# Will this change to a Trainium2 kernel pass its check?

The kernel runs 3 model parts in a row (internlm, longf, tinymoe) on the 8 cores of one Trainium2 chip. It is written with Tile and Bass and kept as a source tree under src/, which a build step joins into one file. The check builds it, runs it in the instruction-level simulator with the race detector on, and compares the outputs with a reference. The source before the change passes.

## The change

~~~diff
--- a/src/internlm/config.py
+++ b/src/internlm/config.py
@@ -13,7 +13,12 @@
 CHUNKS = 2
 ANGLE_PARTS = (range(1), range(1, TILES))
 READ = 768
-FAR = WIDTH - READ
-OWN = TILES * ROWS
-BANK = 512
+NEAR_COLUMNS = READ // 8
+FAR_COLUMNS = (WIDTH - READ) // 8
+BOTH = FAR_COLUMNS + NEAR_COLUMNS
+PACK = TILES * FAR_COLUMNS + NEAR_COLUMNS
+OWN = (TILES - 1) * ROWS
+BANK_OWNERS = 3
+def spot(i):
+    return slice(BOTH + (i - 1) * FAR_COLUMNS, BOTH + i * FAR_COLUMNS) if i else slice(0, BOTH)
 
--- a/src/internlm/loads.py
+++ b/src/internlm/loads.py
@@ -1,7 +1,7 @@
 import concourse.bass as bass
 from src.common.stream import Load
 from src.common.types import P
-from src.internlm.config import ANGLE_PARTS, CHUNKS, ROWS, STEPS, TILES, WEIGHTS
+from src.internlm.config import ANGLE_PARTS, CHUNKS, READ, ROWS, STEPS, TILES, WEIGHTS
 def projection_loads(k, plan, c, weights):
     size = STEPS // CHUNKS
     for w in weights:
@@ -26,7 +26,7 @@
     yield from x[3:]
 def output_loads(k, plan, core):
     yield Load(plan.w_o, plan.w_o[:], k.ins["internlm_w_o"][:, :].rearrange("(g p) n -> p g n", p=P))
-    for i in range(TILES):
-        mine = plan.x_rows[i * ROWS : (i + 1) * ROWS, :]
-        yield Load(plan.x_rows, mine, k.ins["internlm_x"][bass.ds(core * ROWS + i * P, ROWS), :])
+    for i in range(1, TILES):
+        mine = plan.x_rows[(i - 1) * ROWS : i * ROWS, :]
+        yield Load(plan.x_rows, mine, k.ins["internlm_x"][bass.ds(core * ROWS + i * P, ROWS), 0:READ])
 
--- a/src/internlm/output.py
+++ b/src/internlm/output.py
@@ -1,64 +1,64 @@
 from src.common import rows
 from src.common.evac import copy
 from src.common.first import on_first
+from src.common.norms import add_parts
 from src.common.pe import chain
-from src.common.types import CORES, ENGINE, F32, P
-from src.internlm.config import BANK, FAR, OWN, QUERIES, READ, ROWS, TILES, WIDTH
-NEAR = rows.columns(0, READ, READ // 2)
-def share(k, banks, plan, i, columns, out, engine):
+from src.common.types import ALU, CORES, ENGINE, F32, P
+from src.internlm.config import BANK_OWNERS, BOTH, FAR_COLUMNS, NEAR_COLUMNS, OWN, QUERIES, READ, ROWS, TILES, spot
+HALVES = rows.columns(0, READ, READ // 2)
+FAR, FIRST = slice(0, FAR_COLUMNS), slice(FAR_COLUMNS, BOTH)
+def share(k, banks, plan, i, columns):
     bank = banks.take("share", [P, columns.stop - columns.start], F32)
     chain(k.nc, bank[:], [(plan.mixed[i][:, g, :], plan.w_o[:, g, columns]) for g in range(QUERIES)])
-    copy(k.nc, engine, out, bank[:])
-def sums(k, banks, plan, tiles, columns, landings, out, engine):
-    count = len(tiles) * ROWS
-    bank = banks.take("sums", [count, columns.stop - columns.start], F32)
-    mine = k.consts.ident[:OWN, tiles[0] * ROWS : tiles[0] * ROWS + count]
-    shares = [(k.consts.owners(n, len(tiles)), landing) for n, landing in enumerate(landings)]
-    chain(k.nc, bank[:], [(mine, plan.x_rows[:, columns]), *shares])
-    copy(k.nc, engine, out, bank[:])
+    return bank[:]
 def near_part(k, link, plan, i):
     part = plan.near_part.take()
-    for columns, engine in zip(NEAR, ("act", "dve")):
-        share(k, k.parts, plan, i, columns, part[:, columns], engine)
+    for columns, engine in zip(HALVES, ("act", "dve")):
+        copy(k.nc, engine, part[:, columns], share(k, k.parts, plan, i, columns))
     rows.scatter(link, plan.near_parts[i][:], part[:])
 def near_sum(k, link, plan, i):
-    for columns, engine in zip(NEAR, ("act", "dve")):
-        sums(k, k.flips, plan, [i], columns, [plan.near_parts[i][:, columns]], plan.y_rows[i][:, columns], engine)
+    mine = k.consts.ident[:OWN, (i - 1) * ROWS : i * ROWS]
+    for columns, engine in zip(HALVES, ("act", "dve")):
+        bank = k.flips.take("sums", [ROWS, READ // 2], F32)
+        pairs = [(mine, plan.x_rows[:, columns]), (k.consts.owners(), plan.near_parts[i][:, columns])]
+        chain(k.nc, bank[:], pairs)
+        copy(k.nc, engine, plan.y_rows[i][:, columns], bank[:])
     rows.gather(link, plan.y_near[i][:], plan.y_rows[i][:])
-def first_far(i):
-    return READ if i else 0
-def far_part(k, link, plan, i):
-    first, part = first_far(i), plan.far_part.take()
-    for n, columns in enumerate(rows.columns(first, WIDTH, BANK)):
-        out = part[:, columns.start - first : columns.stop - first]
-        share(k, k.parts, plan, i, columns, out, ("act", "dve")[n % 2])
-    rows.scatter(link, plan.far_parts[i][:], part[:, : WIDTH - first])
-def far_sum(k, plan):
-    tiles = range(TILES)
-    for n, columns in enumerate(rows.columns(READ, WIDTH, BANK)):
-        landings = [plan.far_parts[i][:, columns.start - first_far(i) : columns.stop - first_far(i)] for i in tiles]
-        out = plan.y_far[:, columns.start - READ : columns.stop - READ]
-        sums(k, k.far, plan, tiles, columns, landings, out, ("act", "dve")[n % 2])
-    for columns, engine in zip(NEAR, ("act", "dve")):
-        sums(k, k.far, plan, [0], columns, [plan.far_parts[0][:, columns]], plan.y_first[:, columns], engine)
+def by_owners(columns, width, count):
+    for first in range(0, CORES, count):
+        owners = slice(first, min(first + count, CORES))
+        yield owners, slice(columns + owners.start * width, columns + owners.stop * width)
+def far_part(k, link, plan, i, engines=("act", "dve")):
+    part, n = plan.far_part.take(), 0
+    part = part[:] if i == 0 else part[:, :, FAR]
+    for width, first, count, mine in ((FAR_COLUMNS, READ, BANK_OWNERS, FAR), (NEAR_COLUMNS, 0, CORES // 2, FIRST))[: 2 if i == 0 else 1]:
+        for owners, columns in by_owners(first, width, count):
+            bank = share(k, k.parts, plan, i, columns)
+            copy(k.nc, engines[n % len(engines)], part[:, owners, mine], bank.rearrange("t (s c) -> t s c", c=width))
+            n += 1
+    link.scatter(plan.far_parts[i][:], part, "R t S c -> S t R c")
+def far_sum(k, plan, i):
+    out = plan.y_far[:, spot(i)]
+    add_parts(k.nc, out, plan.far_parts[i][:])
+    k.nc.vector.tensor_tensor(out, out, plan.x_far[:, spot(i)], ALU.add)
 def send_far(link, plan):
-    pairs = [(lambda rank: plan.far[rank, :, :], plan.y_far[:]), (lambda rank: plan.first[rank, :, :], plan.y_first[:])]
-    plan.landed = link.to_first([plan.far[:, :, :], plan.first[:, :, :]], pairs)
+    plan.landed = link.to_first([plan.far[:, :, :]], [(lambda rank: plan.far[rank, :, :], plan.y_far[:])])
 def store_near(k, plan, tiles):
     def store():
         for i in tiles:
             k.nc.sync.dma_start(out=k.outs[0][i * P : (i + 1) * P, 0:READ], in_=plan.y_near[i][:])
     on_first(k.tc, store)
 def store_far(k, link, plan):
-    out, queue = k.outs[0], k.nc.sync
-    def put(i, columns, own, others):
-        tile = out[i * P : (i + 1) * P, columns]
-        queue.dma_start(out=tile[0:ROWS, :], in_=own)
-        queue.dma_start(out=tile[ROWS:, :].rearrange("(r t) c -> r t c", t=ROWS), in_=others)
+    out, far = k.outs[0], plan.far[1:, :, :].rearrange("r p c -> p r c")
+    def others(rows, first, width):
+        return rows[:, first + width : first + CORES * width].rearrange("t (r c) -> t r c", c=width)
     def store():
+        queue = k.nc.sync
         for i in range(TILES):
-            mine = slice(i * ROWS, (i + 1) * ROWS)
-            put(i, slice(READ, WIDTH), plan.y_far[mine, :], plan.far[1:, mine, :])
-        put(0, slice(0, READ), plan.y_first[:], plan.first[1:, :, :])
+            tile = out[i * P : (i + 1) * P, :]
+            at = spot(i).start
+            for first, width, at in ((READ, FAR_COLUMNS, at), (0, NEAR_COLUMNS, at + FAR_COLUMNS))[: 1 if i else 2]:
+                queue.dma_start(out=tile[:, first : first + width], in_=plan.y_far[:, at : at + width])
+                queue.dma_start(out=others(tile, first, width), in_=far[:, :, at : at + width])
     link.collect([plan.landed], store, ENGINE.SP)
 
--- a/src/internlm/plan.py
+++ b/src/internlm/plan.py
@@ -1,33 +1,48 @@
 from src.common.arena import A, B, C, D, Ring
 from src.common.memory import GATHERED, WORK, WORK_END, X_OWN, Y_ALL
 from src.common.types import BF16, CORES, F32, P
-from src.internlm.config import ANGLE_PARTS, CHUNKS, FAR, HEAD, OWN, QUERIES, READ, ROWS, STEPS, TILES, TURNED, WEIGHTS, WIDTH
+from src.internlm.config import (
+    ANGLE_PARTS,
+    BOTH,
+    CHUNKS,
+    FAR_COLUMNS,
+    HEAD,
+    OWN,
+    PACK,
+    QUERIES,
+    READ,
+    ROWS,
+    STEPS,
+    TILES,
+    TURNED,
+    WEIGHTS,
+    WIDTH,
+)
 class Plan:
     def __init__(self, k):
         a = k.arena
         tiles = range(TILES)
-        self.x = [a.sbuf("x", [P, WIDTH], BF16, C + 4096 * i, "load-attn1") for i in tiles]
+        self.x = [a.sbuf("x", [P, WIDTH], BF16, C + 4096 * i, "load-attn2" if i == TILES - 1 else "load-attn1") for i in tiles]
         s, self.w = k.area(C + 20_480, C + 36_864), [[None] * len(WEIGHTS) for _ in range(CHUNKS)]
         for w in (1, 2, 0):
             for c in range(CHUNKS):
                 name, width = WEIGHTS[w]
-                self.w[c][w] = s.take(name, [P, STEPS // CHUNKS, width], BF16, "load-attn1" if w else "load-attn2")
+                self.w[c][w] = s.take(name, [P, STEPS // CHUNKS, width], BF16, "load-attn2")
         self.xT = Ring(a, "xT", [P, STEPS, P], BF16, A, 2, "attn1")
         s = k.area(GATHERED, D + 36_864)
         self.near_parts = {i: s.take("near_parts", [P, READ], BF16, "load-attn2") for i in tiles if i}
-        self.far_parts = [s.take("far_parts", [P, FAR if i else WIDTH], BF16, "load-crit2") for i in tiles]
+        self.far_parts = [s.take("far_parts", [P, CORES, FAR_COLUMNS if i else BOTH], BF16, "load-crit2") for i in tiles]
         self.w_o = s.take("w_o", [P, QUERIES, WIDTH], BF16, "load-crit2")
         s = k.area(Y_ALL, Y_ALL + 20_480)
         self.y_near = {i: s.take("y_near", [P, READ], BF16, "load-attn2") for i in tiles if i}
         self.y_rows = {i: s.take("y_rows", [ROWS, READ], BF16, "attn1-ffn2") for i in tiles if i}
-        self.x_rows = s.take("x_rows", [OWN, WIDTH], BF16, "load-crit2")
-        self.first_xT = a.sbuf("first_xT", [P, STEPS, P], BF16, s.at, "attn1-attn2")
-        self.y_far = s.take("y_far", [OWN, FAR], BF16, "crit2-moe")
-        self.y_first = s.take("y_first", [ROWS, READ], BF16, "crit2-moe")
-        self.far = k.nc.dram_tensor("far", [CORES, OWN, FAR], BF16)
-        self.first = k.nc.dram_tensor("first", [CORES, ROWS, READ], BF16)
+        self.x_rows = s.take("x_rows", [OWN, READ], BF16, "load-attn2")
+        self.x_far = s.take("x_far", [P, PACK], BF16, "load-moe")
+        self.y_far = s.take("y_far", [P, PACK], BF16, "crit2-moe")
+        self.far = k.nc.dram_tensor("far", [CORES, P, PACK], BF16)
+        self.first_xT = a.sbuf("first_xT", [P, STEPS, P], BF16, A + 8192, "attn1-attn2")
         self.near_part = Ring(a, "near_part", [P, READ], BF16, B + 33_792, 2, "attn1-attn2")
-        self.far_part = Ring(a, "far_part", [P, WIDTH], BF16, B + 25_600, 2, "proj1-attn2")
+        self.far_part = Ring(a, "far_part", [P, CORES, BOTH], BF16, B + 25_600, 2, "proj1-attn2")
         self.junk = Ring(a, "junk", [P, WIDTH], BF16, A + 24_576, 1, "load-attn1")
         self.xg = Ring(a, "xg", [P, WIDTH], BF16, A + 28_672, 2, "load-attn1")
         self.gain = a.sbuf("gain", [P, WIDTH], BF16, B + 25_600, "load-attn1")
--- a/src/internlm/tokens.py
+++ b/src/internlm/tokens.py
@@ -1,8 +1,9 @@
+import concourse.bass as bass
 from src.common.evac import copy
 from src.common.norms import inverse_root, mean_square
 from src.common.pe import flip
 from src.common.types import ALU, BF16, F32, P
-from src.internlm.config import EPS, STEPS, WIDTH
+from src.internlm.config import EPS, FAR_COLUMNS, NEAR_COLUMNS, READ, STEPS, WIDTH, spot
 HALF = STEPS // 2
 def spread_gain(k, plan):
     size = WIDTH // 4
@@ -13,10 +14,14 @@
 def scale_tokens(k, plan, i):
     plan.scaled[i] = plan.xg.take()
     k.nc.vector.tensor_tensor(plan.scaled[i][:], plan.x[i][:], plan.gain[:], ALU.mult)
-def statistics(k, plan, i):
+def statistics(k, plan, i, core):
     one = slice(i, i + 1)
     mean_square(k.nc, plan.mean_square[:, one], plan.x[i][:], WIDTH, plan.junk.take()[:])
     inverse_root(k.nc, plan.root[:, one], plan.mean_square[:, one], EPS, k.consts.half[:])
+    mine = plan.x_far[:, spot(i)]
+    k.nc.gpsimd.tensor_copy(mine[:, :FAR_COLUMNS], plan.x[i][:, bass.ds(core * FAR_COLUMNS + READ, FAR_COLUMNS)])
+    if i == 0:
+        k.nc.gpsimd.tensor_copy(mine[:, FAR_COLUMNS:], plan.x[i][:, bass.ds(core * NEAR_COLUMNS, NEAR_COLUMNS)])
 def flip_tokens(k, plan, i):
     xT = plan.flipped[i] = plan.xT.take() if i else plan.first_xT
     blocks = plan.scaled[i][:].rearrange("t (p s) -> t s p", s=STEPS)
--- a/src/longf/plan.py
+++ b/src/longf/plan.py
@@ -23,6 +23,7 @@
         self.small = s.ring("small2", [P, 4, HEADS], F32, 4, "attn2-crit2")
         self.qkv = s.take("qkv2", [P, TILES, QKV], BF16, "attn2-crit2")
         self.qkT = s.take("qk2T", [P, 2, TOKENS], BF16, "attn2-crit2")
+        self.near_mask = s.take("near_mask", [NEAR, NEAR_TILES * P], BF16, "attn2-crit2")
         s = k.area(WORK, WORK_END - 1760)
         self.mix = s.take("mix2", [P, TOKENS], BF16, "attn2-ffn2")
         self.mix_all = s.take("mix2_all", [P, CORES, OWN], BF16, "attn2-ffn2")
@@ -30,24 +31,24 @@
         self.scored, self.weighted, self.flipped = {}, {}, {}
     def _near(self, k):
         a = k.arena
-        s = k.area(LATE, LATE + 24_576)
+        s = k.area(LATE, LATE + 4096)
         self.xT = s.ring("x2T", [P, STEPS, P], BF16, 2, "attn2-crit2")
         self.near_mix = s.take("near_mix", [P, NEAR], BF16, "attn2-crit2")
-        self.near_mask = s.take("near_mask", [NEAR, NEAR_TILES * P], BF16, "attn2-crit2")
+        self.near_owners = s.take("near_owners", [NEAR, NEAR_OWN], BF16, "attn2-crit2")
         self.picks = [s.take("pick", [P, NEAR], BF16, "attn2-crit2") for _ in range(2)]
+        s = k.area(LATE + 4096, LATE + 8192)
         self.near_hidden = s.take("near_hidden", [P, HIDDEN_STEPS, NEAR], BF16, "crit2")
         self.near_midT = s.take("near_midT", [P, STEPS, NEAR], BF16, "crit2")
         self.near_part = s.take("near_part", [NEAR, WIDTH], BF16, "crit2")
-        self.near_rows = s.take("near_rows", [NEAR_OWN, WIDTH], BF16, "crit2")
-        self.near_owners = s.take("near_owners", [NEAR, NEAR_OWN], BF16, "attn2-crit2")
         s = k.area(D + 3520, D + 8192)
         self.near_mix_all = s.take("near_mix_all", [P, CORES, NEAR], BF16, "load-crit2")
         self.near_parts = s.take("near_parts", [NEAR, WIDTH], BF16, "load-crit2")
+        self.near_rows = s.take("near_rows", [NEAR_OWN, WIDTH], BF16, "crit2")
         self.near_out_rows = a.sbuf("near_out_rows", [NEAR, WIDTH], BF16, D, "load-crit2")
         s = k.area(D + 1536, D + 3520)
         self.norms = s.take("norms", [P, 2, HALF], BF16, "attn2-ffn2")
         self.params = s.take("params", [P, 2 * STEPS + 1, 8], F32, "attn2-ffn2")
-        s = k.area(WORK_END - 1760, WORK_END)
+        s = k.area(WORK_END - 1760, WORK_END - 128)
         self.scratch = s.ring("scratch2", [P, 24], F32, 2, "crit2-ffn2")
     def _own(self, k):
         s = k.area(X_OWN, Y_ALL)
--- a/src/schedule.py
+++ b/src/schedule.py
@@ -58,7 +58,7 @@
             qkv1.project(k, p, i, c, (0,), (i, c) == (0, 0), c == 1)
         return {
             "load_w_o": lambda: self.load(loads1.output_loads(k, p, self.core)),
-            "stats": lambda i: tokens1.statistics(k, p, i),
+            "stats": lambda i: tokens1.statistics(k, p, i, self.pool_core),
             "flip": lambda i: tokens1.flip_tokens(k, p, i),
             "spread_gain": lambda: tokens1.spread_gain(k, p),
             "scale": lambda i: tokens1.scale_tokens(k, p, i),
@@ -77,8 +77,8 @@
             "mix": lambda i: attention1.mix_values(k, p, i),
             "near_part": lambda i: output1.near_part(k, self.link, p, i),
             "near_sum": lambda i: output1.near_sum(k, self.link, p, i),
-            "far_part": lambda i: output1.far_part(k, self.link, p, i),
-            "far_sum": lambda: output1.far_sum(k, p),
+            "far_part": lambda i, *engines: output1.far_part(k, self.link, p, i, engines or ("act", "dve")),
+            "far_sum": lambda i: output1.far_sum(k, p, i),
             "send_far": lambda: output1.send_far(self.link, p),
             "store_near": lambda *tiles: output1.store_near(k, p, tiles),
             "store_far": lambda: output1.store_far(k, self.link, p),
@@ -87,7 +87,7 @@
         k, p = self.k, self.two
         def last_links():
             arrivals = (p.mix_all, p.midT_all, *p.parts, self.three.parts, self.three.y_all)
-            self.connect([*(t[:] for t in arrivals), self.one.far[:, :, :], self.one.first[:, :, :]], 8, "last")
+            self.connect([*(t[:] for t in arrivals), self.one.far[:, :, :]], 8, "last")
         group = attention2.near_group()
         tile = attention2.tile_group
         near_steps = (
--- a/src/score.py
+++ b/src/score.py
@@ -68,31 +68,32 @@
 load_lift = step("load_lift")
 load_lower = step("load_lower")
 INTERNLM = (
-    spread_gain(), wake(20), scale(0), flip(0), stats(0), load_w_o(), load_biases(), load_rows(), load_lift(1),
+    spread_gain(), wake(20), scale(0), flip(0), stats(0), load_w_o(), load_biases(), load_rows(), load_lift(1, 0),
     kv(0, 0), scale(1), flip(1), stats(1), kv(0, 1), turn_key(), scale(2), load_heads(),
-    kv(1, 0), kv(1, 1), flip_key(), flip(2), stats(2), q(1, 0), q(1, 1), scale(3), turn(1),
-    kv(2, 0), flip(3), stats(3), kv(2, 1), flip_heads(1), q(2, 0), weigh(1), q(2, 1), scale(4), turn(2), late_consts(),
-    kv(3, 0), flip_weights(1), kv(3, 1), flip_heads(2), mix(1), q(3, 0), weigh(2), q(3, 1), turn(3), near_part(1), stats(4),
-    flip(4), flip_weights(2), kv(4, 0), flip_heads(3), mix(2), weigh(3), kv(4, 1), near_part(2), q(4, 0), q(4, 1),
-    flip_weights(3), turn(4), mix(3), flip_heads(4), near_part(3),
+    kv(1, 0), kv(1, 1), flip_key(), flip(2), stats(2), q(1, 0), q(1, 1), scale(3), turn(1), kv(2, 0),
+    flip(3), stats(3), kv(2, 1), flip_heads(1), q(2, 0), begin_weights(1), q(2, 1), end_weights(1), turn(2),
+    kv(3, 0), late_consts(), kv(3, 1), flip_weights(1), q(3, 0), flip_heads(2), mix(1), q(3, 1), begin_weights(2), turn(3), near_part(1),
+    end_weights(2), flip_heads(3), begin_weights(3), flip_weights(2), q(0, 0), mix(2), end_weights(3), near_part(2), q(0, 1),
+    flip_weights(3), mix(3), near_part(3), scale(4), turn_query(),
 )
 CROSSING = (
-    near_sum(1), near_sum(2), near_sum(3), mark_sent(1), load_lift(0, 0, after=1), near_consts(), flip2(0), project2(0), flip2(1),
-    flip_heads2(0), project2(1), flip_heads2(1), begin_weights(4), flip2(2), project2(2), end_weights(4), flip_heads2(2),
+    near_sum(1), near_sum(2), stats(4), flip(4), near_sum(3), mark_sent(1), load_lift(1, 1, after=1), load_lift(0, 1), near_consts(),
+    flip2(0), project2(0), flip2(1), flip_heads2(0), project2(1), flip_heads2(1), flip2(2), project2(2), flip_heads2(2),
 )
 LONGF = (
-    near_attend(0), near(0), near_attend(1), flip_weights(4), near_attend(2), mix(4), near_attend(3), mark_sent(2),
-    load_lift(0, 1, after=2), load_lower(0),
-    near_part(4), q(0, 0), q(0, 1), turn_query(), flip_rows(), flip_query(), far_part(1),
-    near(1), near(2), far_part(2), near_sum(4), near(3), near(4), near(5), near(6),
-    weigh(0), far_part(3), flip_weights(0), mix(0), flip2(3), project2(3), load_small(),
-    near(7), mark_sent(3), load_lift(2, after=3), flip_heads2(3), far_part(4), far_part(0), weigh2(0), weigh2(1), load_own(), widen_gain(),
+    near_attend(0), near_attend(1), near(0), near_attend(2), near_attend(3), mark_sent(2), load_lower(0, after=2),
+    kv(4, 0), kv(4, 1), q(4, 0), flip_rows(), flip_query(),
+    near(1), q(4, 1), near(2), far_part(1, "act"), near(3), near(4), near(5), near(6),
+    turn(4), flip_heads(4), far_part(2),
+    near(7), mark_sent(3), load_lift(0, 0, after=3), load_small(),
+    begin_weights(4), far_part(3), end_weights(4), flip_weights(4), weigh(0), mix(4), near_part(4), flip_weights(0), mix(0), widen_gain(),
 )
 TINYMOE = (
-    flip3(), far_sum(), links(), flip_weights2(0), mix2(0), weigh2(2), flip_weights2(1), lift(0, 0), mix2(1), lift(0, 1),
-    flip_weights2(2),
-    weigh2(3), mix2(2), lift(0, 2), lift(0, 3), flip_weights2(3), mix2(3), own(0), load_lower(1), load_lift(3),
-    load_lower(2), lift(1, 0), scales(), send_far(), lift(1, 1), lift(1, 2), factors(), gate(0), lift(1, 3), gate(1),
+    flip3(), near_sum(4), lift(0, 0), far_part(4), lift(0, 1), far_part(0), load_lift(2, 1), lift(0, 2), flip2(3), project2(3), load_lift(2, 0),
+    far_sum(1), far_sum(2), flip_heads2(3), lift(0, 3), weigh2(0), weigh2(1), flip_weights2(0), mix2(0), far_sum(3),
+    flip_weights2(1), mix2(1), lift(1, 0), weigh2(2), far_sum(4), lift(1, 1), flip_weights2(2), mix2(2), weigh2(3), far_sum(0), load_own(), links(),
+    lift(1, 2), flip_weights2(3), mix2(3), own(0), load_lower(1), load_lift(3),
+    load_lower(2), scales(), send_far(), lift(1, 3), factors(), gate(0), gate(1),
     spread_norm(0), spread_norm(1), lower(0), lift(2, 0), lift(2, 1), own(1), lift(2, 2), lift(2, 3), own(2), mark_sent(6),
     load_lift(4, after=6), load_lower(3), load_lower(4), gate(2), lower(1), expert(3), own_lift(0), own_lift(1), own_lift(2),
     own_lower(0), own_lower(1), own_lower(2), own(3), own_lower(3), own_lower(4), own_lower(5), own(4),
--- a/src/tinymoe/plan.py
+++ b/src/tinymoe/plan.py
@@ -4,7 +4,7 @@
 from src.tinymoe.config import COLUMNS, EXPERTS, HIDDEN, HIDDEN_STEPS, SOURCE_WIDTH, STEPS, TOKENS, WIDTH
 MATRIX = 12_288
 PLACES = (
-    (A, "proj1-moe", A + 2 * MATRIX, "attn2-moe"),
+    (A, "crit2-moe", A + 2 * MATRIX, "attn2-moe"),
     (B, "load-moe", B + 2 * MATRIX, "crit2-moe"),
     (C + MATRIX, "ffn2-moe", C, "moe"),
     (A, "moe2", A + 2 * MATRIX, "moe2"),
@@ -33,6 +33,7 @@
         self.yT = d.take("yT", [P, source, TOKENS], BF16, "moe-moe2")
         self.squares = d.take("squares", [P, source, TOKENS], BF16, "moe")
         self.hidden = k.area(D, D + 1536).ring("hidden3", [P, HIDDEN_STEPS, TOKENS], BF16, 2, "moe-moe2")
+        s = k.area(WORK_END - 128, WORK_END)
         self.gain_raw = s.take("gain3", [P, STEPS // 2, 2], BF16, "attn2-moe2")
         self.gain = s.take("gain3_wide", [P, STEPS // 2, 2], F32, "attn2-moe2")
         self.gates = s.take("gates", [TOKENS, EXPERTS], BF16, "attn2-moe2")
~~~

## Review

The diff passes self.pool_core into statistics and moves many steps in src/score.py, while the hunks in src/schedule.py show only fragments. Where is pool_core set, and what do connect, links and load do around lines 1 to 80 of src/schedule.py?

~~~text
$ cat -n src/schedule.py | sed -n '1,80p'
1	from contextlib import ExitStack
2	from src import score
3	from src.common.exchange import exchange
4	from src.common.pe import keep_warm
5	from src.common.program import Program
6	from src.common.types import ENGINE, F32, P
7	from src.internlm import attention as attention1
8	from src.internlm import loads as loads1
9	from src.internlm import output as output1
10	from src.internlm import qkv as qkv1
11	from src.internlm import tokens as tokens1
12	from src.internlm.plan import Plan as Plan1
13	from src.longf import attention as attention2
14	from src.longf import loads as loads2
15	from src.longf import near, own
16	from src.longf import params as params2
17	from src.longf import qkv as qkv2
18	from src.longf import tokens as tokens2
19	from src.longf.plan import Plan as Plan2
20	from src.tinymoe import experts as experts3
21	from src.tinymoe import loads as loads3
22	from src.tinymoe import output as output3
23	from src.tinymoe import tokens as tokens3
24	from src.tinymoe.pipeline import Pipeline
25	from src.tinymoe.plan import Plan as Plan3
26	LATER_SENDS = 8
27	class Schedule:
28	    def __init__(self, k):
29	        self.k = k
30	        self.one, self.two, self.three = Plan1(k), Plan2(k), Plan3(k)
31	        self.links = ExitStack()
32	        self.link = self.mark = None
33	        self.steps = self.internlm() | self.longf() | self.tinymoe()
34	    def connect(self, outs, sends, stream=None, spare=0):
35	        self.links.close()
36	        self.link = self.links.enter_context(exchange(self.k.tc, outs, sends, stream, spare))
37	    def play(self, steps):
38	        for step in steps:
39	            self.mark = step.after
40	            self.steps[step.name](*step.numbers)
41	    def load(self, loads):
42	        self.k.stream.load(loads, self.mark)
43	    def begin(self):
44	        self.load(loads1.first_loads(self.k, self.one))
45	        self.core, self.pool_core = self.k.nc.sync.partition_id(), self.k.nc.gpsimd.partition_id()
46	        one, two = self.one, self.two
47	        arrivals = (*one.near_parts.values(), *one.y_near.values(), *one.far_parts, two.near_mix_all, two.near_parts, two.near_out_rows)
48	        self.connect([t[:] for t in arrivals], len(arrivals), spare=LATER_SENDS)
49	    def internlm(self):
50	        k, p = self.k, self.one
51	        def kv(i, c):
52	            if c == 0:
53	                qkv1.open_bank(k, p, i)
54	            qkv1.project(k, p, i, c, (1, 2), c == 0, (i, c) == (0, 1))
55	        def q(i, c):
56	            if (i, c) == (0, 0):
57	                qkv1.open_bank(k, p, i)
58	            qkv1.project(k, p, i, c, (0,), (i, c) == (0, 0), c == 1)
59	        return {
60	            "load_w_o": lambda: self.load(loads1.output_loads(k, p, self.core)),
61	            "stats": lambda i: tokens1.statistics(k, p, i),
62	            "flip": lambda i: tokens1.flip_tokens(k, p, i),
63	            "spread_gain": lambda: tokens1.spread_gain(k, p),
64	            "scale": lambda i: tokens1.scale_tokens(k, p, i),
65	            "kv": kv,
66	            "q": q,
67	            "turn": lambda i: qkv1.turn_heads(k, p, i),
68	            "turn_key": lambda: qkv1.turn_heads(k, p, 0, qkv1.KEY),
69	            "turn_query": lambda: qkv1.turn_heads(k, p, 0, qkv1.QUERY),
70	            "flip_key": lambda: qkv1.flip_heads(k, p, 0, qkv1.KEY),
71	            "flip_query": lambda: qkv1.flip_heads(k, p, 0, qkv1.QUERY),
72	            "flip_heads": lambda i: qkv1.flip_heads(k, p, i),
73	            "weigh": lambda i: attention1.weigh(k, p, i),
74	            "begin_weights": lambda i: attention1.begin_weights(k, p, i),
75	            "end_weights": lambda i: attention1.end_weights(k, p, i),
76	            "flip_weights": lambda i: attention1.flip_weights(k, p, i),
77	            "mix": lambda i: attention1.mix_values(k, p, i),
78	            "near_part": lambda i: output1.near_part(k, self.link, p, i),
79	            "near_sum": lambda i: output1.near_sum(k, self.link, p, i),
80	            "far_part": lambda i: output1.far_part(k, self.link, p, i),
~~~

The lines showed pool_core set in begin at line 45 and one link made at line 48 with a spare of LATER_SENDS. The diff changes lifetimes such as load-attn2 in Arena and k.area. What do src/common/program.py lines set up for k.area and the arena?

~~~text
$ cat -n src/common/program.py | sed -n '1,70p'
1	from src.common.arena import END, SMALL, Area, Arena, Banks
2	from src.common.consts import Consts
3	from src.common.order import Marks
4	from src.common.stream import Stream
5	CONSTANTS_END = SMALL + 1376
6	class Program:
7	    def __init__(self, tc, ins, outs, stack):
8	        self.tc, self.nc, self.ins, self.outs = tc, tc.nc, ins, outs
9	        self.arena = Arena(tc, stack)
10	        self.consts = Consts(self.nc, Area(self.arena, SMALL, CONSTANTS_END))
11	        self.marks = Marks(tc)
12	        self.stream = Stream(tc, self.marks)
13	        self.flips = Banks(self.arena, [0, 1])
14	        self.spread = Banks(self.arena, [2, 3, 4, 5])
15	        self.pairs = Banks(self.arena, [2, 3])
16	        self.wide = Banks(self.arena, [2, 3, 4, 5], width=2)
17	        self.turns = Banks(self.arena, [5, 4])
18	        self.mixes = Banks(self.arena, [5])
19	        self.heads = Banks(self.arena, [6, 7])
20	        self.parts = Banks(self.arena, [4, 5])
21	        self.far = Banks(self.arena, [6, 7])
22	        self.near = Banks(self.arena, [2, 3])
23	        self.scores = Banks(self.arena, [4, 5, 0, 1, 4, 5, 4, 5, 4, 5])
24	        self.sums = Banks(self.arena, [6, 7])
25	        self.lifts = Banks(self.arena, [2, 3, 4, 5])
26	        self.lone = Banks(self.arena, [0])
27	        self.own = Banks(self.arena, [0, 4, 5])
28	    def area(self, start=CONSTANTS_END, end=END):
29	        return Area(self.arena, start, end)
~~~

Lines 13 to 27 showed that several Banks lists share PSUM banks: parts has 4 and 5, scores 4, 5, 0, 1, heads 6 and 7, lifts 2 to 5. The file does not define Arena. What do Arena, Ring, Area and Banks in src/common/arena.py do about lifetimes, and what happens when a bank is taken while an older tile awaits a reader?

~~~text
$ cat -n src/common/arena.py | sed -n '1,80p'
1	from math import prod
2	from src.common.types import BYTES
3	SLOT = 36_864
4	A, B, C, D = (n * SLOT for n in range(4))
5	SMALL = 4 * SLOT
6	END = 212_800
7	BANK = 2048
8	PHASES = ("load", "attn1", "proj1", "attn2", "crit2", "ffn2", "moe", "moe2", "out")
9	def size_of(shape, dtype):
10	    return -(-prod(shape[1:]) * BYTES[dtype] // 32) * 32
11	class Arena:
12	    def __init__(self, tc, stack):
13	        self.pool = stack.enter_context(tc.sbuf_pool(name="arena", bufs=1))
14	        self.banks = stack.enter_context(tc.psum_pool(name="banks", bufs=1))
15	        self.spots = []
16	        self.count = 0
17	    def fresh(self, name):
18	        self.count += 1
19	        return f"{name}_{self.count}"
20	    def claim(self, name, at, size, life):
21	        first, last = (PHASES.index(x) for x in (life.split("-") * 2)[:2])
22	        assert at % 32 == 0 and at + size <= END, (name, at, size)
23	        for other, lo, hi, since, until in self.spots:
24	            clash = at < hi and lo < at + size and first <= until and since <= last
25	            assert not clash, f"{name} and {other} share bytes"
26	        self.spots.append((name, at, at + size, first, last))
27	    def put(self, name, shape, dtype, at):
28	        label = self.fresh(name)
29	        return self.pool.tile(list(shape), dtype, name=label, tag=label, offset=at)
30	    def sbuf(self, name, shape, dtype, at, life):
31	        self.claim(name, at, size_of(shape, dtype), life)
32	        return self.put(name, shape, dtype, at)
33	    def psum(self, name, shape, dtype, bank):
34	        assert bank + -(-prod(shape[1:]) * BYTES[dtype] // BANK) <= 8, name
35	        label = self.fresh(name)
36	        return self.banks.tile(list(shape), dtype, name=label, tag=label, offset=bank * BANK)
37	class Area:
38	    def __init__(self, arena, start, end):
39	        self.arena, self.at, self.end = arena, start, end
40	    def _room(self, name, shape, dtype, count=1):
41	        at = self.at
42	        self.at += size_of(shape, dtype) * count
43	        assert self.at <= self.end, f"{name} ends at {self.at}, past {self.end}"
44	        return at
45	    def take(self, name, shape, dtype, life):
46	        return self.arena.sbuf(name, shape, dtype, self._room(name, shape, dtype), life)
47	    def ring(self, name, shape, dtype, count, life):
48	        return Ring(self.arena, name, shape, dtype, self._room(name, shape, dtype, count), count, life)
49	class Banks:
50	    def __init__(self, arena, banks, width=1):
51	        self.arena, self.places, self.turn = arena, banks[::width], 0
52	    def take(self, name, shape, dtype):
53	        bank = self.places[self.turn % len(self.places)]
54	        self.turn += 1
55	        return self.arena.psum(name, shape, dtype, bank)
56	class Ring:
57	    def __init__(self, arena, name, shape, dtype, at, count, life):
58	        self.arena, self.name, self.shape, self.dtype, self.at, self.count, self.turn = arena, name, list(shape), dtype, at, count, 0
59	        self.size = size_of(shape, dtype)
60	        arena.claim(name, at, self.size * count, life)
61	    def take(self):
62	        at = self.at + self.size * (self.turn % self.count)
63	        self.turn += 1
64	        return self.arena.put(self.name, self.shape, self.dtype, at)
~~~

Lines 49 to 55 showed that Banks.take hands out a bank by turn with no check of the older tile; claim, at lines 20 to 26, compares byte ranges and declared lives. The TINYMOE hunk weaves far_part(4), far_part(0) and flip2(3) between lift steps. Which banks do the lift steps in src/tinymoe/experts.py take, and when are they emptied?

~~~text
$ cat -n src/tinymoe/experts.py | sed -n '1,60p'
1	from src.common.pe import chain
2	from src.common.types import ALU, F32, FN, P
3	from src.tinymoe.config import BANK_COLUMNS, EXPERTS, HIDDEN_STEPS, SOURCE_WIDTH, STEPS, TOKENS, WIDTH
4	def lift_banks(k, count=2):
5	    return [k.lifts.take("lift", [P, HIDDEN_STEPS, TOKENS], F32) for _ in range(count)]
6	def lift_matrix(k, plan, w, bank, steps):
7	    for f in steps:
8	        last = chain(k.nc, bank[:, f, :], [(w[:, s, f * P : (f + 1) * P], plan.hT[:, s, :]) for s in range(STEPS)])
9	    return last
10	def lift(k, plan, x, quarter, sums):
11	    which, half = divmod(quarter, 2)
12	    if half == 0:
13	        sums += lift_banks(k, 1)
14	    lift_matrix(k, plan, (plan.gate, plan.up)[which][x], sums[which], (2 * half, 2 * half + 1))
15	def gate(k, plan, x, sums):
16	    nc = k.nc
17	    gated, lifted, hidden = plan.gated.take(), plan.lifted.take(), plan.hidden.take()
18	    wide = [P, HIDDEN_STEPS, TOKENS]
19	    nc.vector.tensor_tensor(gated[:], sums[0][:], plan.root[:].unsqueeze(1).to_broadcast(wide), ALU.mult)
20	    nc.scalar.activation(gated[:], gated[:], FN.Silu)
21	    nc.vector.tensor_tensor(lifted[:], sums[1][:], plan.factor[:, x, :].unsqueeze(1).to_broadcast(wide), ALU.mult)
22	    nc.vector.tensor_tensor(hidden[:], gated[:], lifted[:], ALU.mult)
23	    return hidden
24	def lower(k, plan, x, hidden, sums):
25	    if x == EXPERTS - 1:
26	        for c, bank in enumerate(sums):
27	            residual(k, plan, c, bank)
28	    for c, bank in enumerate(sums):
29	        for f in range(HIDDEN_STEPS):
30	            columns = plan.down[x][:, f, c * BANK_COLUMNS : (c + 1) * BANK_COLUMNS]
31	            first, last = (x, f) == (0, 0), (x, f) == (EXPERTS - 1, HIDDEN_STEPS - 1)
32	            end = k.nc.tensor.matmul(bank[:], lhsT=hidden[:, f, :], rhs=columns, start=first, stop=last, skip_group_check=True)
33	    return end
34	def residual(k, plan, c, bank):
35	    for at in range(0, BANK_COLUMNS, 2 * P):
36	        s = (c * BANK_COLUMNS + at) // (2 * P) % (SOURCE_WIDTH // (2 * P))
37	        for b in range(2):
38	            out = bank[:, at + b : at + 2 * P : 2]
39	            k.nc.tensor.matmul(out, lhsT=plan.yT[:, 2 * s + b, :], rhs=k.consts.eighth[:], start=False, stop=False, skip_group_check=True)
40	def output_banks(k):
41	    return [k.arena.psum("down3", [TOKENS, BANK_COLUMNS], F32, bank) for bank in (1, 6, 7)][: WIDTH // BANK_COLUMNS]
~~~

Lines 4 to 14 of experts.py showed one bank taken at quarters 0 and 2, read only in gate at lines 19 and 21; with lifts at 2 to 5, expert 0 holds 2 and 3, expert 1 holds 4 and 5. Which steps take banks in src/, and from which lists?

~~~text
$ grep -rnE '(banks|scores|flips|spread|pairs|wide|turns|mixes|heads|parts|near|far|sums|lifts|lone|own)\.take\(|\.psum\(|k\.(scores|flips|spread|pairs|wide|turns|mixes|heads|parts|near|far|sums|lifts|lone|own)\b' src
src/tinymoe/tokens.py:10:        bank, mine = k.flips.take("flip", [P, SOURCE_STEPS // 2, TOKENS], BF16), range(b, SOURCE_STEPS, 2)
src/tinymoe/tokens.py:21:    total = k.sums.take("squares", [TOKENS, 1], F32)
src/tinymoe/tokens.py:32:    root = k.sums.take("root", [P, TOKENS], F32)
src/tinymoe/tokens.py:35:    factor = k.sums.take("factor", [P, EXPERTS, TOKENS], F32)
src/tinymoe/experts.py:5:    return [k.lifts.take("lift", [P, HIDDEN_STEPS, TOKENS], F32) for _ in range(count)]
src/tinymoe/experts.py:41:    return [k.arena.psum("down3", [TOKENS, BANK_COLUMNS], F32, bank) for bank in (1, 6, 7)][: WIDTH // BANK_COLUMNS]
src/schedule.py:124:            "wake": lambda n: keep_warm(k.nc, k.flips.take("warm", [P, P], F32)[:], k.consts.ident[:], n),
src/schedule.py:125:            "warm": lambda n, bank=0: keep_warm(k.nc, k.arena.psum("warm", [P, 512], F32, bank)[:], p.w_o[:, 0, 0:512], 2 * n),
src/internlm/tokens.py:10:        columns, bank = slice(n * size, (n + 1) * size), k.spread.take("gain", [P, size], F32)
src/internlm/tokens.py:24:        bank = k.flips.take("flip", [P, HALF, P], BF16)
src/internlm/output.py:9:    bank = banks.take("share", [P, columns.stop - columns.start], F32)
src/internlm/output.py:14:    bank = banks.take("sums", [count, columns.stop - columns.start], F32)
src/internlm/output.py:22:        share(k, k.parts, plan, i, columns, part[:, columns], engine)
src/internlm/output.py:26:        sums(k, k.flips, plan, [i], columns, [plan.near_parts[i][:, columns]], plan.y_rows[i][:, columns], engine)
src/internlm/output.py:34:        share(k, k.parts, plan, i, columns, out, ("act", "dve")[n % 2])
src/internlm/output.py:41:        sums(k, k.far, plan, tiles, columns, landings, out, ("act", "dve")[n % 2])
src/internlm/output.py:43:        sums(k, k.far, plan, [0], columns, [plan.far_parts[0][:, columns]], plan.y_first[:, columns], engine)
src/internlm/attention.py:8:    ring = k.pairs if i < BANK_TILES else k.wide
src/internlm/attention.py:31:        bank = k.turns.take("turn", [P, count, P], BF16)
src/internlm/attention.py:36:    out = k.mixes.take("mix", [HEAD, QUERIES, P], F32)
src/internlm/qkv.py:11:    plan.projected[i] = k.heads.take("qkv", [P, QKV], F32)
src/internlm/qkv.py:40:    bank = k.flips.take("flip", [P, len(heads), P], BF16)
src/common/arena.py:55:        return self.arena.psum(name, shape, dtype, bank)
src/longf/params.py:8:    bank = k.flips.take("flip", [P, BLOCKS, 8], BF16)
src/longf/tokens.py:9:    bank = k.flips.take("flip", [P, STEPS, P], BF16)
src/longf/near.py:21:    return [k.near.take(name, [count, HALF], F32) for _ in range(2)]
src/longf/near.py:40:        bank = k.flips.take("flip", [P, STEPS // 2, NEAR], BF16)
src/longf/near.py:47:    bank = k.sums.take("near_hidden", [P, HIDDEN_STEPS, NEAR], F32)
src/longf/own.py:10:    out = k.lone.take("out2", [P, HALF], F32)
src/longf/own.py:19:    bank = k.lone.take("flip", [P, BLOCKS, P], BF16)
src/longf/own.py:28:    out = k.sums.take("spread", [P, HALF], F32)
src/longf/own.py:34:    bank = k.own.take("hidden2", [P, TOKENS], F32)
src/longf/own.py:38:    bank = k.own.take("down2", [P, TOKENS], F32)
src/longf/own.py:53:    bank = k.lone.take("rows", [P, BLOCKS, P], F32)
src/longf/attention.py:23:    out = k.scores.take("score2", [group.count, width], F32)
src/longf/attention.py:44:        bank = k.flips.take("flip", [P, len(group.keys), group.count], BF16)
src/longf/attention.py:51:    sums = k.sums.take("mix2", [P, group.count], F32)
src/longf/qkv.py:7:    out = k.sums.take("qkv2", [P, QKV], F32)
src/longf/qkv.py:12:    bank = k.flips.take("flip", [P, 2, P], BF16)
~~~

Grep listed scores.take at line 23 of src/longf/attention.py alone, and lifts at experts.py:5. LONGF and TINYMOE in the diff run near_attend(0) to near_attend(3) and weigh2(0) to weigh2(3). How many score banks does each take?

~~~text
$ cat -n src/longf/attention.py | sed -n '1,62p'
1	from dataclasses import dataclass
2	from src.common.evac import copy
3	from src.common.pe import chain, flip
4	from src.common.softmax import softmax
5	from src.common.types import BF16, CORES, F32, P
6	from src.longf.config import HEAD, HEADS, NEAR, NEAR_TILES, SCALE, TILES
7	@dataclass(frozen=True)
8	class Group:
9	    queries: slice
10	    count: int
11	    keys: range
12	def near_group():
13	    return Group(slice(1, 2 * NEAR, 2), NEAR, range(NEAR_TILES))
14	def tile_group(j):
15	    return Group(slice(j * P, (j + 1) * P), P, range(max(0, j - 1), min(TILES, j + 2)))
16	def masks(k, plan, group):
17	    if group.count == NEAR:
18	        return [(0, plan.near_mask)]
19	    own = group.queries.start // P
20	    return [(n * P, k.consts.since if key < own else k.consts.upto) for n, key in enumerate(group.keys) if key != own]
21	def score(k, plan, group, h):
22	    width = len(group.keys) * P
23	    out = k.scores.take("score2", [group.count, width], F32)
24	    mine = slice(h * HEAD, (h + 1) * HEAD)
25	    keys = plan.qkT[mine, 1, group.keys[0] * P : (group.keys[-1] + 1) * P]
26	    k.nc.tensor.matmul(out[:], lhsT=plan.qkT[mine, 0, group.queries], rhs=keys, start=True, stop=False)
27	    adds = masks(k, plan, group)
28	    for last, (at, mask) in enumerate(adds, 1):
29	        pair = (k.consts.ident[: group.count, : group.count], mask[:])
30	        chain(k.nc, out[:, at : at + mask.shape[-1]], [pair], start=False, stop=last == len(adds))
31	    return out
32	def score_heads(k, plan, group):
33	    plan.scored[group] = [score(k, plan, group, h)[:] for h in range(HEADS)]
34	def soften(k, plan, group):
35	    tiles = plan.weighted[group] = [plan.weights.take() for _ in range(HEADS)]
36	    flat = [t[: group.count].rearrange("t j r -> t (j r)")[:, : len(group.keys) * P] for t in tiles]
37	    softmax(k.nc, flat, plan.scored[group], SCALE, plan.small.take()[: group.count])
38	def weigh(k, plan, group):
39	    score_heads(k, plan, group)
40	    soften(k, plan, group)
41	def flip_weights(k, plan, group):
42	    turned = []
43	    for h, engine in enumerate(("dve", "act")):
44	        bank = k.flips.take("flip", [P, len(group.keys), group.count], BF16)
45	        weights = plan.weighted[group][h]
46	        flip(k.nc, bank, [weights[: group.count, n, :] for n in range(len(group.keys))], k.consts.ident)
47	        turned.append(plan.weightsT.take())
48	        copy(k.nc, engine, turned[h][:, : len(group.keys), : group.count], bank[:])
49	    plan.weighted[group] = turned
50	def mix_values(k, plan, group, out):
51	    sums = k.sums.take("mix2", [P, group.count], F32)
52	    for h in range(HEADS):
53	        at = 2 * HEADS * HEAD + h * HEAD
54	        turned = plan.weighted[group][h]
55	        pairs = [(plan.qkv[:, key, at : at + HEAD], turned[:, n, : group.count]) for n, key in enumerate(group.keys)]
56	        chain(k.nc, sums[h * HEAD : (h + 1) * HEAD, :], pairs)
57	    copy(k.nc, "act", out, sums[:] if group.count == NEAR else sums[:].rearrange("e (s t) -> e s t", s=CORES))
58	def owned(plan, j):
59	    return plan.mix[:].rearrange("e (s j t) -> e s j t", s=CORES, j=TILES)[:, :, j, :]
60	def gather_near(link, plan):
61	    link.gather(plan.near_mix_all[:], plan.near_mix[:], "R e t -> S e R t")
62	def scatter_own(link, plan):
~~~

Line 23 takes one score bank per head, and mix2 and flip take sums and flips. If HEADS is 2, weigh2(2) would likely draw banks 4 and 5 after lift(1, 0) drew bank 4. How do near_attend, weigh2 and lift in src/schedule.py, whose longf hunk the diff touches, call these functions?

~~~text
$ cat -n src/schedule.py | sed -n '81,160p'
81	            "far_sum": lambda: output1.far_sum(k, p),
82	            "send_far": lambda: output1.send_far(self.link, p),
83	            "store_near": lambda *tiles: output1.store_near(k, p, tiles),
84	            "store_far": lambda: output1.store_far(k, self.link, p),
85	        }
86	    def longf(self):
87	        k, p = self.k, self.two
88	        def last_links():
89	            arrivals = (p.mix_all, p.midT_all, *p.parts, self.three.parts, self.three.y_all)
90	            self.connect([*(t[:] for t in arrivals), self.one.far[:, :, :], self.one.first[:, :, :]], 8, "last")
91	        group = attention2.near_group()
92	        tile = attention2.tile_group
93	        near_steps = (
94	            lambda: near.begin_projection(k, p, self.one),
95	            lambda: near.end_projection(k, p),
96	            lambda: near.norm_mid(k, p),
97	            lambda: near.flip_mid(k, p),
98	            lambda: near.lift(k, p),
99	            lambda: near.begin_lower(k, p),
100	            lambda: near.lower(k, self.link, p),
101	            lambda: near.sum_parts(k, self.link, p),
102	        )
103	        near_attention = (
104	            lambda: attention2.score_heads(k, p, group),
105	            lambda: attention2.soften(k, p, group),
106	            lambda: attention2.flip_weights(k, p, group),
107	            lambda: (attention2.mix_values(k, p, group, p.near_mix[:]), attention2.gather_near(self.link, p)),
108	        )
109	        own_steps = (
110	            lambda: attention2.scatter_own(self.link, p),
111	            lambda: own.project(k, p),
112	            lambda: own.gather_mid(k, self.link, p),
113	            lambda: own.scatter_parts(self.link, p, 0),
114	            lambda: own.scatter_parts(self.link, p, 1),
115	            lambda: own.add(k, p),
116	            lambda: own.finish(k, p),
117	            lambda: own.send(self.link, p),
118	        )
119	        return {
120	            "mark": lambda n: k.marks.pass_by(k.nc.tensor, n),
121	            "mark_sent": lambda n: k.marks.pass_by(k.nc.gpsimd, n),
122	            "hold_sends": lambda n: k.marks.hold_sends(n),
123	            "late_consts": lambda: k.consts.late(),
124	            "wake": lambda n: keep_warm(k.nc, k.flips.take("warm", [P, P], F32)[:], k.consts.ident[:], n),
125	            "warm": lambda n, bank=0: keep_warm(k.nc, k.arena.psum("warm", [P, 512], F32, bank)[:], p.w_o[:, 0, 0:512], 2 * n),
126	            "near_consts": lambda: near.constants(k, p),
127	            "flip_rows": lambda: params2.flip_rows(k, p),
128	            "spread_norm": lambda n: own.spread_norm(k, p, n),
129	            "flip2": lambda j: tokens2.flip_tokens(k, p, self.one, j),
130	            "project2": lambda j: qkv2.project(k, p, j),
131	            "flip_heads2": lambda j: qkv2.flip_heads(k, p, j),
132	            "links": last_links,
133	            "load_heads": lambda: self.load(loads2.head_loads(k, p, self.pool_core)),
134	            "load_biases": lambda: self.load(loads2.bias_loads(k, p, self.core)),
135	            "load_rows": lambda: self.load(loads2.row_loads(k, p)),
136	            "load_own": lambda: loads2.load_own_rows(k, p, self.one),
137	            "weigh2": lambda j: attention2.weigh(k, p, tile(j)),
138	            "flip_weights2": lambda j: attention2.flip_weights(k, p, tile(j)),
139	            "mix2": lambda j: attention2.mix_values(k, p, tile(j), attention2.owned(p, j)),
140	            "near_attend": lambda n: near_attention[n](),
141	            "near": lambda n: near_steps[n](),
142	            "own": lambda n: own_steps[n](),
143	            "own_lift": lambda f: own.lift(k, p, f),
144	            "own_lower": lambda s: own.lower(k, p, s),
145	        }
146	    def tinymoe(self):
147	        k, p = self.k, self.three
148	        sums, hidden = {}, {}
149	        def lift(x, *quarters):
150	            for quarter in quarters or range(4):
151	                experts3.lift(k, p, x, quarter, sums.setdefault(x, []))
152	        def gate(x):
153	            hidden[x] = experts3.gate(k, p, x, sums[x])
154	        pipeline = Pipeline(k.tc)
155	        def step(x):
156	            hidden[x] = pipeline.step(k, p, x, hidden[x - 1], self.sums)
157	        def lower(x):
158	            if x == 0:
159	                self.sums = experts3.output_banks(k)
160	            experts3.lower(k, p, x, hidden[x], self.sums)
~~~

Line 137 ties weigh2 to attention2.weigh, and line 151 ties lift(1, 0) to experts3.lift, which takes one lift bank at quarter 0. Hence lift(1, 0) holds bank 4 until gate(1), and weigh2(2), placed between it and lift(1, 1), draws bank 4. What does Tile do with a new tile at an offset where a live tile lies?

~~~text
$ grep -rnE 'offset=|overlap|released|deadlock|Deadlock|reuse|stale' docs
(library or docs, not printed)
~~~

Those lines gave no rule, but docs/SKILL.md near line 167 pointed to a Tile page, 02-tile.md, for tiles placed at an offset and for deadlocks found at compile time. Which lines state the rule for tiles sharing bytes at an offset, where weigh2(2) meets lift(1, 0)?

~~~text
$ grep -rnE 'offset=N|offset=|same bytes|share bytes|overlapping tile|Deadlock detected|tile_release|last use' docs/programming-models/02-tile.md
grep: docs/programming-models/02-tile.md: No such file or directory
~~~

The grep found no such file, so the rule for shared bytes is still unread; SKILL.md likely counts paths from docs/trainium-docs, the folder in the printed results. Under that folder, which lines say what a tile placed at an offset waits for when an older tile on those bytes is still used later?

~~~text
$ grep -rnE 'offset=N|offset=|same bytes|share bytes|Deadlock detected|last use|tile slot' docs/trainium-docs/programming-models
(library or docs, not printed)
~~~

Line 48 of docs/trainium-docs/programming-models/02-tile.md, which the grep pointed to, says a new tile's first write waits on earlier tiles, but the printed line is cut off; line 206, on manual schedules, says that the compile stops with a deadlock when the pool slot an instruction needs is freed solely by something written after it on its own engine. What does the rest of line 48 say?

~~~text
$ cat -n docs/trainium-docs/programming-models/02-tile.md | sed -n '44,66p'
(library or docs, not printed)
~~~

Line 48 answers: for a tile placed with offset=, the first write waits until older tiles on those bytes have been used for the last time. So weigh2(2) in bank 4 would wait on gate(1), if lift tile 1 and the two score takes fall as computed. What is HEADS, who uses lift_banks, in which order were the steps, and is the schedule manual?

~~~text
$ grep -rnE '^(HEADS|TILES|TOKENS|NEAR|NEAR_TILES|HIDDEN|HIDDEN_STEPS)\b|manual_schedule|weigh2\(|near_attend\(|lift_banks|k\.lifts|k\.scores|experts3\.lift|\.play\(|lift\([0-9], ?[0-9]\)' src
src/tinymoe/experts.py:4:def lift_banks(k, count=2):
src/tinymoe/experts.py:5:    return [k.lifts.take("lift", [P, HIDDEN_STEPS, TOKENS], F32) for _ in range(count)]
src/tinymoe/experts.py:13:        sums += lift_banks(k, 1)
src/tinymoe/config.py:1:TOKENS = 96
src/tinymoe/config.py:5:HIDDEN = 512
src/tinymoe/config.py:7:HIDDEN_STEPS = HIDDEN // 128
src/tinymoe/pipeline.py:3:from src.tinymoe.experts import lift_banks, lift_matrix, lower
src/tinymoe/pipeline.py:12:        banks, gated, lifted, hidden = lift_banks(k), plan.gated.take(), plan.lifted.take(), plan.hidden.take()
src/score.py:84:    near_attend(0), near(0), near_attend(1), flip_weights(4), near_attend(2), mix(4), near_attend(3), mark_sent(2),
src/score.py:89:    near(7), mark_sent(3), load_lift(2, after=3), flip_heads2(3), far_part(4), far_part(0), weigh2(0), weigh2(1), load_own(), widen_gain(),
src/score.py:92:    flip3(), far_sum(), links(), flip_weights2(0), mix2(0), weigh2(2), flip_weights2(1), lift(0, 0), mix2(1), lift(0, 1),
src/score.py:94:    weigh2(3), mix2(2), lift(0, 2), lift(0, 3), flip_weights2(3), mix2(3), own(0), load_lower(1), load_lift(3),
src/score.py:95:    load_lower(2), lift(1, 0), scales(), send_far(), lift(1, 1), lift(1, 2), factors(), gate(0), lift(1, 3), gate(1),
src/score.py:96:    spread_norm(0), spread_norm(1), lower(0), lift(2, 0), lift(2, 1), own(1), lift(2, 2), lift(2, 3), own(2), mark_sent(6),
src/schedule.py:151:                experts3.lift(k, p, x, quarter, sums.setdefault(x, []))
src/schedule.py:186:    with tc.manual_schedule():
src/schedule.py:190:            s.play(steps)
src/internlm/config.py:2:TOKENS = 640
src/internlm/config.py:4:TILES = TOKENS // 128
src/internlm/output.py:7:NEAR = rows.columns(0, READ, READ // 2)
src/longf/config.py:1:TOKENS = 512
src/longf/config.py:3:TILES = TOKENS // 128
src/longf/config.py:5:HEADS = 2
src/longf/config.py:9:HIDDEN = 3072
src/longf/config.py:10:HIDDEN_STEPS = HIDDEN // 8 // 128
src/longf/config.py:18:NEAR = 96
src/longf/config.py:19:NEAR_TILES = 3
src/longf/attention.py:23:    out = k.scores.take("score2", [group.count, width], F32)
~~~

The last lines showed HEADS = 2 in src/longf/config.py:5, lift_banks in experts.py and pipeline.py, and play under manual_schedule at src/schedule.py:186, so each engine keeps the written order. Does the score tile of weigh2(2) meet the unfinished lift tile in bank 4, and do SBUF lives stay open?

## Verdict

1. The change rewrites src/score.py: lift(1, 0) now precedes weigh2(2), and lift(1, 1), weigh2(3), lift(1, 2), lift(1, 3) and gate(1) follow. Before, weigh2(2) and weigh2(3) both stood ahead of lift(1, 0) (lines 92 to 95).
2. Lifts rotate through banks 2, 3, 4, 5 (program.py:25). experts.py:13 takes one at quarters 0 and 2, so lift(0, 0) takes 2, lift(0, 2) takes 3 and lift(1, 0) takes 4. Lift(1, 1) writes bank 4 again, and gate(1) reads it at experts.py:19.
3. Scores rotate through 4, 5, 0, 1, 4, 5, 4, 5, 4, 5 (program.py:23), with HEADS = 2 takes per call (attention.py:23, 33). near_attend(0) takes 4, 5; weigh2(0) takes 0, 1; weigh2(1) takes 4, 5; weigh2(2) takes 4, 5.
4. Banks.take does not check the older tile in the bank (arena.py:52-55). For tiles placed with offset=, Tile holds the first write to a tile until older tiles on those bytes have been used for the last time (02-tile.md:48).
5. The first score matmul of weigh2(2) (attention.py:26) therefore waits for gate(1), which needs lift(1, 1). Those matmuls stand later on the same tensor engine, and schedule.py:186 keeps the written order. The wait is a cycle, so the build likely stops.
6. Still open, not read: the SBUF claims of the moved tiles, the load marks and the far exchange counts. The bank 4 cycle weighs most: deadlock.

Forecast: deadlock.

## The check

~~~text
tile_stack_internlm_longf_tinymoe.py: 40 modules, 1549 lines
E   concourse.bass_interp.DeadlockException: Deadlock detected!
E   Tile x2_own_84_194 (needed by I-1862, InstDMACopy from src/longf/loads.py:31) is waiting for a slot of tag 'x2_own_84' (without tag= or offset=, a tile's tag is its name) of pool 'arena' (bufs=1); live tiles on the bytes of that tag's free slots: far_parts_27_137.
E   Tile score2_333_1770 (needed by I-1771, InstMatmult from src/longf/attention.py:26) is waiting for a slot of tag 'score2_333' (without tag= or offset=, a tile's tag is its name) of pool 'banks' (bufs=1); live tiles on the bytes of that tag's free slots: lift_332_1745.
E   Tile mid2T_all_83_193 (needed by I-1871, InstRemoteDMABroadcastHostgenTriggerAnt from src/common/exchange.py:24) is waiting for a slot of tag 'mid2T_all_83' (without tag= or offset=, a tile's tag is its name) of pool 'arena' (bufs=1); live tiles on the bytes of that tag's free slots: far_parts_27_137.
E   If tiles on the same bytes must be live at the same time, give one of them other bytes, for example with offset= or a larger ring window.
Core 0 deadlocked waiting for tile slot x2_own_84_194 (space=SB, bytes=98304, tag=Some("x2_own_84_arena_97")) in I-1862
Core 0 deadlocked waiting for tile slot score2_333_1770 (space=PSUM, bytes=262144, tag=Some("score2_333_banks_100")) in I-1771
Core 0 deadlocked waiting for tile slot mid2T_all_83_193 (space=SB, bytes=786432, tag=Some("mid2T_all_83_arena_97")) in I-1871
(cores stuck: [0]; every core's waits and its program are in check.log)
1 failed
~~~

## Finding the cause

The output names score2 of attention.py:26 waiting on live lift_332, as traced, and two SBUF tiles waiting on far_parts_27. src/ now holds the changed kernel. Which steps stand around weigh2(2), weigh2(3), lift(1, 0) and far_sum in src/score.py?

~~~text
$ cat -n src/score.py | sed -n '66,116p'
66	expert = step("expert")
67	finish = step("finish")
68	load_lift = step("load_lift")
69	load_lower = step("load_lower")
70	INTERNLM = (
71	    spread_gain(), wake(20), scale(0), flip(0), stats(0), load_w_o(), load_biases(), load_rows(), load_lift(1, 0),
72	    kv(0, 0), scale(1), flip(1), stats(1), kv(0, 1), turn_key(), scale(2), load_heads(),
73	    kv(1, 0), kv(1, 1), flip_key(), flip(2), stats(2), q(1, 0), q(1, 1), scale(3), turn(1), kv(2, 0),
74	    flip(3), stats(3), kv(2, 1), flip_heads(1), q(2, 0), begin_weights(1), q(2, 1), end_weights(1), turn(2),
75	    kv(3, 0), late_consts(), kv(3, 1), flip_weights(1), q(3, 0), flip_heads(2), mix(1), q(3, 1), begin_weights(2), turn(3), near_part(1),
76	    end_weights(2), flip_heads(3), begin_weights(3), flip_weights(2), q(0, 0), mix(2), end_weights(3), near_part(2), q(0, 1),
77	    flip_weights(3), mix(3), near_part(3), scale(4), turn_query(),
78	)
79	CROSSING = (
80	    near_sum(1), near_sum(2), stats(4), flip(4), near_sum(3), mark_sent(1), load_lift(1, 1, after=1), load_lift(0, 1), near_consts(),
81	    flip2(0), project2(0), flip2(1), flip_heads2(0), project2(1), flip_heads2(1), flip2(2), project2(2), flip_heads2(2),
82	)
83	LONGF = (
84	    near_attend(0), near_attend(1), near(0), near_attend(2), near_attend(3), mark_sent(2), load_lower(0, after=2),
85	    kv(4, 0), kv(4, 1), q(4, 0), flip_rows(), flip_query(),
86	    near(1), q(4, 1), near(2), far_part(1, "act"), near(3), near(4), near(5), near(6),
87	    turn(4), flip_heads(4), far_part(2),
88	    near(7), mark_sent(3), load_lift(0, 0, after=3), load_small(),
89	    begin_weights(4), far_part(3), end_weights(4), flip_weights(4), weigh(0), mix(4), near_part(4), flip_weights(0), mix(0), widen_gain(),
90	)
91	TINYMOE = (
92	    flip3(), near_sum(4), lift(0, 0), far_part(4), lift(0, 1), far_part(0), load_lift(2, 1), lift(0, 2), flip2(3), project2(3), load_lift(2, 0),
93	    far_sum(1), far_sum(2), flip_heads2(3), lift(0, 3), weigh2(0), weigh2(1), flip_weights2(0), mix2(0), far_sum(3),
94	    flip_weights2(1), mix2(1), lift(1, 0), weigh2(2), far_sum(4), lift(1, 1), flip_weights2(2), mix2(2), weigh2(3), far_sum(0), load_own(), links(),
95	    lift(1, 2), flip_weights2(3), mix2(3), own(0), load_lower(1), load_lift(3),
96	    load_lower(2), scales(), send_far(), lift(1, 3), factors(), gate(0), gate(1),
97	    spread_norm(0), spread_norm(1), lower(0), lift(2, 0), lift(2, 1), own(1), lift(2, 2), lift(2, 3), own(2), mark_sent(6),
98	    load_lift(4, after=6), load_lower(3), load_lower(4), gate(2), lower(1), expert(3), own_lift(0), own_lift(1), own_lift(2),
99	    own_lower(0), own_lower(1), own_lower(2), own(3), own_lower(3), own_lower(4), own_lower(5), own(4),
100	    store_near(1, 2, 3, 4), store_far(), expert(4), own(5), lower(4), finish(0), own(6), own(7), finish(1), finish(2),
101	)
~~~

The message gives instruction numbers I-1771, I-1862 and I-1871 and live tiles lift_332 and far_parts_27, and says every wait is in check.log. Which other waits and holders does check.log list for these instructions, and is the last user of far_parts_27 held behind I-1771?

~~~text
$ grep -rnE 'I-1771\b|lift_332|far_parts_27|score2_33[0-9]|I-1862\b' check.log
2:Core 0, ins I-1772, InstMatmult from src/common/pe.py:6 deadlocked waiting for instruction I-1771, InstMatmult from src/longf/attention.py:26 to start in instruction I-1772
3:Core 0, ins I-1773, InstMatmult from src/common/pe.py:6 deadlocked waiting for instruction I-1771, InstMatmult from src/longf/attention.py:26 to start in instruction I-1773
9:Core 0, ins I-1781, InstTensorReduce from src/common/softmax.py:5 deadlocked waiting for instruction I-1771, InstMatmult from src/longf/attention.py:26 to complete in instruction I-1781
115:Core 0, ins I-1840, InstMatmult from src/longf/attention.py:26 deadlocked waiting for instruction I-1771, InstMatmult from src/longf/attention.py:26 to start in instruction I-1840
149:Core 0, ins I-1863, InstDMACopy from src/longf/loads.py:31 deadlocked waiting for instruction I-1862, InstDMACopy from src/longf/loads.py:31 to start in instruction I-1863
641:Core 0, ins I-2210, InstMatmult from src/longf/own.py:11 deadlocked waiting for instruction I-1862, InstDMACopy from src/longf/loads.py:31 to complete in instruction I-2210
2526:Core 0, ins I-3584, BassTilePoolBoundary (release boundary of pool banks) from src/main.py:10 deadlocked waiting for instruction I-1771, InstMatmult from src/longf/attention.py:26 to complete in instruction I-3584
2949:Core 0, ins I-3585, BassTilePoolBoundary (release boundary of pool arena) from src/main.py:10 deadlocked waiting for instruction I-1862, InstDMACopy from src/longf/loads.py:31 to complete in instruction I-3585
3873:Core 0, ins I-3585, BassTilePoolBoundary (release boundary of pool arena) from src/main.py:10 deadlocked waiting for instruction I-1771, InstMatmult from src/longf/attention.py:26 to complete in instruction I-3585
4057:Core 0, ins I-3869, BassTileRelease from test_sim_stack_internlm_longf_tinymoe.py::865 deadlocked waiting for instruction I-1862, InstDMACopy from src/longf/loads.py:31 to complete in instruction I-3869
4342:Core 0, ins I-3894, BassTileRelease from test_sim_stack_internlm_longf_tinymoe.py::865 deadlocked waiting for instruction I-1771, InstMatmult from src/longf/attention.py:26 to complete in instruction I-3894
4969:Core 0, ins I-3920, BassTileRelease from test_sim_stack_internlm_longf_tinymoe.py::865 deadlocked waiting for instruction I-1862, InstDMACopy from src/longf/loads.py:31 to complete in instruction I-3920
6003:Core 0 deadlocked waiting for tile slot x2_own_84_194 (space=SB, bytes=98304, tag=Some("x2_own_84_arena_97")) in instruction I-1862
6004:Core 0 deadlocked waiting for tile slot score2_333_1770 (space=PSUM, bytes=262144, tag=Some("score2_333_banks_100")) in instruction I-1771
[cut]
~~~

The log answers: I-1771, the score matmul of attention.py:26, waits for a release in PSUM, and I-1773, I-1781 and I-1840 wait for it; the last user of far_parts_27 was not printed, likely a far_sum behind it. Line 94 of src/score.py puts lift(1, 0) before weigh2(2). Do score banks 0 and 1 for weigh2(2) and weigh2(3) remove the cycle?

The message names score2_333 (I-1771, attention.py:26) waiting for the bytes of live lift_332. The change put lift(1, 0) before weigh2(2) in line 94 of src/score.py. lift(1, 0) is the third draw from lifts (program.py:25), hence bank 4; weigh2(2) is the seventh and eighth draw from scores (program.py:23), hence banks 4 and 5. The lift tile is used until gate(1) in line 96, after lift(1, 1), whose matmuls stand behind I-1771 on the tensor engine in the manual schedule. Neither can go first. weigh2(3), the ninth and tenth draw, would meet bank 4 likewise. The waits on far_parts_27 are likely consequences: far_sum(4) and far_sum(0) stand behind weigh2(2) in line 94.

~~~diff
--- a/src/common/program.py
+++ b/src/common/program.py
@@ -20,7 +20,7 @@
         self.parts = Banks(self.arena, [4, 5])
         self.far = Banks(self.arena, [6, 7])
         self.near = Banks(self.arena, [2, 3])
-        self.scores = Banks(self.arena, [4, 5, 0, 1, 4, 5, 4, 5, 4, 5])
+        self.scores = Banks(self.arena, [4, 5, 0, 1, 4, 5, 0, 1, 0, 1])
         self.sums = Banks(self.arena, [6, 7])
         self.lifts = Banks(self.arena, [2, 3, 4, 5])
         self.lone = Banks(self.arena, [0])
~~~

The build likely finds no cycle: weigh2(2) and weigh2(3) draw banks 0 and 1, shared there with flip tiles that are copied out in the same step, while the lift tiles of expert 1 keep banks 4 and 5. The run then likely passes; SBUF orders not read remain the main risk.

~~~text
tile_stack_internlm_longf_tinymoe.py: 40 modules, 1549 lines
Relative error of output 0 in the simulator: 4.048e-03
Relative error of output 1 in the simulator: 7.064e-03
Relative error of output 2 in the simulator: 8.037e-03
1 passed
~~~

## Why

The build stopped in Tile's scheduler: score2_333, needed by I-1771 (src/longf/attention.py:26), waited for the bytes of live lift_332. In the changed src/score.py, lift(1, 0) draws bank 4, and weigh2(2) then draws banks 4 and 5. The lift tile is read in gate(1), after lift(1, 1), whose matmuls are written behind I-1771 on the tensor engine under manual_schedule, so neither could go first. With only src/common/program.py:23 changed, giving the last four score draws banks 0 and 1, the check passed, so the waits on far_parts_27 went too. That patch moved weigh2(2) and weigh2(3) together; whether weigh2(3) alone would block is not isolated. To carry away: weigh2(2) drawing bank 4 between lift(1, 0) and gate(1) failed, while drawing it before lift(1, 0), or drawing banks 0 and 1 instead, held.

Read before the verdict: src/schedule.py:1-80, src/common/program.py:1-70, src/common/arena.py:1-80, src/tinymoe/experts.py:1-60, src/longf/attention.py:1-62, src/schedule.py:81-160, docs/trainium-docs/programming-models/02-tile.md:44-66.
